# Will this change to a Trainium2 kernel pass its check?

The kernel runs 3 model parts in a row (f5, fnetb, gmlpl) on the 8 cores of one Trainium2 chip. It is written with Tile and Bass and kept as a source tree under src/, which a build step joins into one file. The check builds it, runs it in the instruction-level simulator with the race detector on, and compares the outputs with a reference. The source before the change passes.

## The change

~~~diff
--- a/src/f5/attend.py
+++ b/src/f5/attend.py
@@ -4,84 +4,111 @@
 from src.f5.proj import split
 from src.f5.qkv import values
 UNITS = [(h, th) for h in range(2) for th in range(2)]
-def maxima(k, unit, m, ring):
-    (h, th), nc = unit, k.nc
-    cut = slice(HALF * th + 128 * m, HALF * th + 128 * m + 128)
-    for j in range(2):
-        ps = ring.next()[:, 0, :HALF]
-        nc.tensor.matmul(ps, lhsT=k[f"f5.q{h}"][:, cut], rhs=k[f"f5.k{h}"][:, HALF * j : HALF * j + HALF], start=True, stop=True)
-        nc.vector.tensor_reduce(out=k["f5.max"][:, 2 * h + th, m, j : j + 1], in_=ps, axis=AX.X, op=ALU.max)
-def row(k, unit, ring):
-    (h, th), nc = unit, k.nc
-    at = 2 * h + th
-    nc.vector.tensor_reduce(out=k["f5.maxb"][:, at, :], in_=k["f5.max"][:, at, :, :], axis=AX.X, op=ALU.max)
-    ps = ring.next()
-    for m in range(3):
-        nc.tensor.matmul(
-            ps[64:65, 0, 128 * m : 128 * m + 128], lhsT=k["f5.maxb"][:, at, m : m + 1], rhs=k["c.idb"][:], start=True, stop=True
-        )
-    nc.scalar.copy(out=k[f"f5.q{h}"][64:65, HALF * th : HALF * th + HALF], in_=ps[64:65, 0, :HALF])
-def scores(k, unit, r, ring):
-    (h, th), nc = unit, k.nc
-    ps = ring.next()
-    for j in range(2):
-        keys = k[f"f5.k{h}"][:, 128 * (r + j) : 128 * (r + j) + 128]
-        nc.tensor.matmul(ps[:, j, :HALF], lhsT=keys, rhs=k[f"f5.q{h}"][:, HALF * th : HALF * th + HALF], start=True, stop=True)
-    k.tables.activate(k[f"f5.p{th}"][:, r : r + 2, :], ps[:, :, :HALF], ACT.Exp, scale=SCALE)
-def mix(k, unit, r, acc):
-    h, th = unit
-    for j in range(2):
-        k.nc.tensor.matmul(
-            acc, lhsT=k["f5.v"][:, r + j, h, :], rhs=k[f"f5.p{th}"][:, r + j, :], start=r + j == 0, stop=r + j == TILES - 1
-        )
-def halves(unit, acc):
-    return (acc[64 * x : 64 * x + 64, :] for x in ((0, 1) if unit[0] == 0 else (1, 0)))
-def place(unit):
-    h, th = unit
-    return slice(64 * h, 64 * h + 64), slice(HALF * th, HALF * th + HALF)
-def invert(k, unit, acc, step):
-    rec = k["f5.sum"][place(unit)]
-    if step == 0:
-        k.tables.activate(rec, [*halves(unit, acc)][1], ACT.Ln)
-    else:
-        k.tables.activate(rec, rec, ACT.Exp, scale=-1.0)
-def normalize(k, unit, acc):
-    at = place(unit)
-    k.nc.vector.tensor_tensor(out=k["f5.mix"][at], in0=[*halves(unit, acc)][0], in1=k["f5.sum"][at], op=ALU.mult)
+class Steps:
+    def __init__(self, k):
+        self.k, self.pipe = k, k.pipe
+        self.small = [k.arena.bank(b) for b in (0, 1)]
+        self.wide = [k.arena.bank(b, 2) for b in (4, 6)]
+        self.accs = [k.arena.bank(b) for b in (2, 3)]
+        self.free = {}
+        self.turns = [0, 0]
+        self.top, self.row_done, self.weighed, self.inverse = {}, {}, {}, {}
+    def tiles(self):
+        names = [f"f5.{n}{h}" for n in "qkp" for h in range(2)] + ["f5.v", "f5.max", "f5.maxb", "f5.sum", "f5.mix", "c.idb"]
+        return [*(self.k[n] for n in names), *self.small, *self.wide, *self.accs]
+    def bank(self, ring, which):
+        i = self.turns[which] % len(ring)
+        self.turns[which] += 1
+        self.pipe.wait("pe", self.free.get((which, i)))
+        return ring[i], (which, i)
+    def maxima(self, unit, m):
+        (h, th), k, pipe = unit, self.k, self.pipe
+        cut = slice(HALF * th + 128 * m, HALF * th + 128 * m + 128)
+        for j in range(2):
+            ps, key = self.bank(self.small, 0)
+            keys = k[f"f5.k{h}"][:, HALF * j : HALF * j + HALF]
+            pipe.wait("dve", pipe.mark("pe", k.nc.tensor.matmul(ps[:, 0, :HALF], lhsT=k[f"f5.q{h}"][:, cut], rhs=keys, start=True, stop=True)))
+            out = k["f5.max"][:, 2 * h + th, m, j : j + 1]
+            self.free[key] = self.top[unit] = pipe.mark("dve", k.nc.vector.tensor_reduce(out=out, in_=ps[:, 0, :HALF], axis=AX.X, op=ALU.max))
+    def row(self, unit):
+        (h, th), k, pipe = unit, self.k, self.pipe
+        at = 2 * h + th
+        pipe.wait("dve", self.top[unit])
+        small = k.nc.vector.tensor_reduce(out=k["f5.maxb"][:, at, :], in_=k["f5.max"][:, at, :, :], axis=AX.X, op=ALU.max)
+        ps, key = self.bank(self.small, 0)
+        pipe.wait("pe", pipe.mark("dve", small))
+        for m in range(3):
+            out = ps[64:65, 0, 128 * m : 128 * m + 128]
+            last = k.nc.tensor.matmul(out, lhsT=k["f5.maxb"][:, at, m : m + 1], rhs=k["c.idb"][:], start=True, stop=True)
+        pipe.wait("act", pipe.mark("pe", last))
+        copy = k.nc.scalar.copy(out=k[f"f5.q{h}"][64:65, HALF * th : HALF * th + HALF], in_=ps[64:65, 0, :HALF])
+        self.free[key] = self.row_done[unit] = pipe.mark("act", copy)
+    def scores(self, unit, r):
+        (h, th), k, pipe = unit, self.k, self.pipe
+        ps, key = self.bank(self.wide, 1)
+        pipe.wait("pe", self.row_done[unit])
+        for j in range(2):
+            keys = k[f"f5.k{h}"][:, 128 * (r + j) : 128 * (r + j) + 128]
+            last = k.nc.tensor.matmul(ps[:, j, :HALF], lhsT=keys, rhs=k[f"f5.q{h}"][:, HALF * th : HALF * th + HALF], start=True, stop=True)
+        pipe.wait("act", pipe.mark("pe", last), self.free.get(("p", th, r)))
+        exp = k.tables.activate(k[f"f5.p{th}"][:, r : r + 2, :], ps[:, :, :HALF], ACT.Exp, scale=SCALE)
+        self.free[key] = self.weighed[unit, r] = pipe.mark("act", exp)
+    def mix(self, unit, r):
+        (h, th), k, at = unit, self.k, 2 * unit[0] + unit[1]
+        self.pipe.wait("pe", self.weighed[unit, r], self.free.get(("acc", at % 2)) if r == 0 else None)
+        for j in range(2):
+            last = k.nc.tensor.matmul(
+                self.accs[at % 2][:, 0, :HALF], lhsT=k["f5.v"][:, r + j, h, :], rhs=k[f"f5.p{th}"][:, r + j, :],
+                start=r + j == 0, stop=r + j == TILES - 1,
+            )
+        self.free["p", th, r] = self.pipe.mark("pe", last)
+    def place(self, unit):
+        (h, th), acc = unit, self.accs[(2 * unit[0] + unit[1]) % 2][:, 0, :HALF]
+        at = slice(64 * h, 64 * h + 64), slice(HALF * th, HALF * th + HALF)
+        return at, acc[64 * h : 64 * h + 64, :], acc[64 - 64 * h : 128 - 64 * h, :]
+    def invert(self, unit, step):
+        k, pipe, (at, _, sums) = self.k, self.pipe, self.place(unit)
+        rec = k["f5.sum"][at]
+        pipe.wait("act", self.free["p", unit[1], 4] if step == 0 else self.inverse[unit])
+        inst = k.tables.activate(rec, sums, ACT.Ln) if step == 0 else k.tables.activate(rec, rec, ACT.Exp, scale=-1.0)
+        self.inverse[unit] = pipe.mark("act", inst)
+    def normalize(self, unit):
+        k, (at, values, _) = self.k, self.place(unit)
+        self.pipe.wait("dve", self.inverse[unit])
+        inst = k.nc.vector.tensor_tensor(out=k["f5.mix"][at], in0=values, in1=k["f5.sum"][at], op=ALU.mult)
+        self.free["acc", (2 * unit[0] + unit[1]) % 2] = self.pipe.mark("dve", inst)
+def prologue(k):
+    split(k)
+    ring = BankRing(k.arena, (2, 3, 6, 7))
+    for m in range(2, TILES):
+        values(k, m, ring)
 def run(k):
-    small, wide = BankRing(k.arena, (0, 1)), BankRing(k.arena, (4, 6), 2)
+    prologue(k)
+    steps = Steps(k)
     tiles = [(unit, m) for unit in UNITS for m in range(3)]
-    def ahead(i):
-        if i < len(tiles):
-            maxima(k, *tiles[i], small)
-    accs, steps, rest = {}, [(u, r) for u in range(4) for r in range(3)], BankRing(k.arena, (2, 3))
-    split(k)
-    for i in range(3):
-        ahead(i)
-        if i < 2:
-            values(k, 2 + i, rest)
-    row(k, UNITS[0], small)
-    values(k, 4, rest)
-    values(k, 5, rest)
-    ahead(3)
-    for i, (u, r) in enumerate(steps):
-        scores(k, UNITS[u], 2 * r, wide)
-        if r == 0:
-            accs[u] = k.arena.bank(2 + u % 2)[:, 0, :HALF]
-        ahead(4 + i)
-        if i:
-            v, s = steps[i - 1]
-            mix(k, UNITS[v], 2 * s, accs[v])
-        if r < 2 and u > 0:
-            invert(k, UNITS[u - 1], accs[u - 1], r)
-        if r == 1 and u < 3:
-            row(k, UNITS[u + 1], small)
-        if r == 2 and u > 0:
-            normalize(k, UNITS[u - 1], accs[u - 1])
-    mix(k, UNITS[3], 4, accs[3])
-    invert(k, UNITS[3], accs[3], 0)
-    invert(k, UNITS[3], accs[3], 1)
-    k.tables.swap(ACT.Sqrt)
-    normalize(k, UNITS[3], accs[3])
+    order = [(u, r) for u in range(4) for r in range(3)]
+    with k.pipe.section(steps.tiles()):
+        for tile in tiles[:3]:
+            steps.maxima(*tile)
+        steps.row(UNITS[0])
+        steps.maxima(*tiles[3])
+        for i, (u, r) in enumerate(order):
+            steps.scores(UNITS[u], 2 * r)
+            if 4 + i < len(tiles):
+                steps.maxima(*tiles[4 + i])
+            if i:
+                v, s = order[i - 1]
+                steps.mix(UNITS[v], 2 * s)
+            if u and r < 2:
+                steps.invert(UNITS[u - 1], r)
+            if r == 1 and u < 3:
+                steps.row(UNITS[u + 1])
+            if u and r == 2:
+                steps.normalize(UNITS[u - 1])
+        steps.mix(UNITS[3], 4)
+        steps.invert(UNITS[3], 0)
+        steps.invert(UNITS[3], 1)
+        k.tables.swap(ACT.Sqrt)
+        steps.normalize(UNITS[3])
     k.exchange.scatter([(k["f5.all"][:], k["f5.mix"][:], "R p (S t) -> S p R t")])
 
--- a/src/fnetb/norm.py
+++ b/src/fnetb/norm.py
@@ -7,7 +7,7 @@
     ps = k.arena.bank(5)[:, 0, :]
     nc.tensor.matmul(ps[:, 0:2], lhsT=k["c.avg"][:], rhs=st[:, 6:8], start=True, stop=True)
     nc.tensor.matmul(ps[:, 2:3], lhsT=k["c.dif"][:], rhs=st[:, 6:7], start=True, stop=True)
-    warm(k, 2.5, 7)
+    warm(k, 1.1, 7)
     nc.vector.tensor_copy(out=st[:, 9:11], in_=ps[:, 1:3])
     nc.vector.scalar_tensor_tensor(
         out=st[:, 11:12], in0=st[:, 10:11], scalar=st[:, 10:11], in1=st[:, 9:10], op0=ALU.mult, op1=ALU.add
--- a/src/gmlpl/inner.py
+++ b/src/gmlpl/inner.py
@@ -45,5 +45,4 @@
         accumulate(k, ps, [(W_U.view(k, t, 128 * m, 128), k["g.hT"][:, t, :]) for t in range(KD)])
         k.tables.activate(k["g.uT"][:, m, :], ps, ACT.Gelu_apprx_tanh, bias=column(k, "b_in0", m))
     k.tables.swap(ACT.Sqrt)
-    warm(k, 4.0, 4)
 
--- a/src/gmlpl/plan.py
+++ b/src/gmlpl/plan.py
@@ -8,9 +8,9 @@
     Slot("g.cols", (128, N_ROWS), F32, "fb.down0", "g.out"),
     Slot("g.wp", (128, 2, 256), BF16, "f5.proj", "fb.mix1"),
     Slot("g.wpT", (128, 2, 256), BF16, "fb.down0", "g.out"),
-    Slot("g.small", (1, 1024), F32, "f5.proj", "fb.mix1"),
-    Slot("g.smallb", (1, 1024), BF16, "f5.proj", "fb.mix1"),
-    Slot("g.ones", (128, 1), BF16, "fb.down0", "fb.mix1"),
+    Slot("g.small", (1, 1024), F32, "f5.proj", "g.in"),
+    Slot("g.smallb", (1, 1024), BF16, "f5.proj", "g.in"),
+    Slot("g.ones", (128, 1), BF16, "fb.down0", "g.in"),
     Slot("g.add", (128, KC, 256), F32, "fb.down0", "g.out"),
     Slot("g.bout", (128, 128), BF16, "f5.proj", "g.out"),
     Slot("g.x", (128, 2, 768), BF16, "fb.down0", "g.out"),
--- a/src/gmlpl/position.py
+++ b/src/gmlpl/position.py
@@ -15,11 +15,10 @@
         for s in range(2):
             transpose(k, ps[:, s, 128 * t : 128 * t + 128], wp[:, t, 128 * s : 128 * s + 128])
     nc.vector.tensor_copy(out=wpT[:], in_=ps)
-    added(k)
 def added(k):
     nc, small, raw = k.nc, k["g.small"], k["g.smallb"]
     nc.vector.memset(k["g.ones"][:], 1.0)
-    ps = k.arena.bank(5)
+    ps = k.arena.bank(3)
     for s in range(2):
         nc.tensor.matmul(ps[0:1, 0, :256], lhsT=k["g.ones"][:], rhs=k["g.wpT"][:, s, :], start=s == 0, stop=s == 1)
     nc.vector.tensor_copy(out=small[:, 768:1024], in_=ps[0:1, 0, :256])
@@ -27,7 +26,7 @@
     nc.vector.tensor_copy(out=small[:, 512:768], in_=raw[:, 512:768])
     ones = k["c.idf"][0:1, 0:1].broadcast_to([1, 128])
     for m in range(KC):
-        ps = k.arena.bank(7)
+        ps = k.arena.bank(m)
         nc.tensor.matmul(ps[:, 0, :256], lhsT=small[:, 128 * m : 128 * m + 128], rhs=small[:, 768:1024], start=True, stop=False)
         nc.tensor.matmul(ps[:, 0, :256], lhsT=ones, rhs=small[:, 512:768], start=False, stop=True)
         nc.vector.tensor_copy(out=k["g.add"][:, m, :], in_=ps[:, 0, :256])
--- a/src/schedule.py
+++ b/src/schedule.py
@@ -79,7 +79,7 @@
             fb_hand.again(k)
             k.exchange.ready(k["g.x"][:], k["fb.out"][:], k["f5.side"][:], k["f5.low"][:], sends=3)
             position.prepare(k)
-            warm(k, 3.0, 5)
+            warm(k, 3.5, 5)
         else:
             fb_norm.run(k, "b1", k["fb.x2"][:])
             fb_hand.leave(k)
@@ -94,6 +94,7 @@
     k.exchange.ready(k["g.parts"][:])
     outer.residual(k)
     inner.other_half(k)
+    position.added(k)
     outer.gate(k)
     outer.project(k)
     k.exchange.ready(k["g.out"][:])
~~~

## Review

The diff moves the end of the slots g.small, g.smallb and g.ones from fb.mix1 to g.in, and src/schedule.py now calls position.added after inner.other_half. Where in src/ are the stage names, the slots and the calls of position.added and the arena defined and used?

~~~text
$ grep -rnE '"g\.in"|g\.small|g\.ones|g\.add"|position\.|added\(|def bank|enter\(|stage\(|k\.pipe|class Pipe|class Arena' src
src/gmlpl/inner.py:20:        center(k, xn[:, j, :], x[:, j, :], st[:, 24:25], st[:, 26:27])
src/gmlpl/plan.py:4:    *W_U.slots("fb.mix1", "g.in"),
src/gmlpl/plan.py:5:    *W_V.slots("fb.mix1", "g.in"),
src/gmlpl/plan.py:11:    Slot("g.small", (1, 1024), F32, "f5.proj", "fb.mix1"),
src/gmlpl/plan.py:12:    Slot("g.smallb", (1, 1024), BF16, "f5.proj", "fb.mix1"),
src/gmlpl/plan.py:13:    Slot("g.ones", (128, 1), BF16, "fb.down0", "fb.mix1"),
src/gmlpl/plan.py:14:    Slot("g.add", (128, KC, 256), F32, "fb.down0", "g.out"),
src/gmlpl/plan.py:17:    Slot("g.x8", (128, 2, 1024), BF16, "g.in", "g.out"),
src/gmlpl/plan.py:18:    Slot("g.stat", (128, 2, 32), F32, "g.in", "g.out"),
src/gmlpl/plan.py:19:    Slot("g.xn", (128, 2, 768), BF16, "g.in", "g.in"),
src/gmlpl/plan.py:20:    Slot("g.hT", (128, KD, 256), BF16, "g.in", "g.in"),
src/gmlpl/plan.py:21:    Slot("g.v", (128, 2, CH), F32, "g.in", "g.out"),
src/gmlpl/plan.py:22:    Slot("g.uT", (128, KC, 256), BF16, "g.in", "g.out"),
src/gmlpl/plan.py:23:    Slot("g.bn", (128, 2, 6), F32, "g.in", "g.in"),
src/gmlpl/load.py:14:    pool.dma_start(out=k["g.smallb"][:, 0:CH], in_=ins["gmlpl_b_s0"][:].unsqueeze(0))
src/gmlpl/load.py:15:    pool.dma_start(out=k["g.smallb"][:, 512:768], in_=ins["gmlpl_b_pos0"].rearrange("t one -> one t"))
src/gmlpl/position.py:18:    added(k)
src/gmlpl/position.py:19:def added(k):
src/gmlpl/position.py:20:    nc, small, raw = k.nc, k["g.small"], k["g.smallb"]
src/gmlpl/position.py:21:    nc.vector.memset(k["g.ones"][:], 1.0)
src/gmlpl/position.py:24:        nc.tensor.matmul(ps[0:1, 0, :256], lhsT=k["g.ones"][:], rhs=k["g.wpT"][:, s, :], start=s == 0, stop=s == 1)
src/gmlpl/position.py:33:        nc.vector.tensor_copy(out=k["g.add"][:, m, :], in_=ps[:, 0, :256])
src/gmlpl/outer.py:13:        center(k, k["g.vn"][:, j, :], k["g.v"][:, j, :], st[:, j, 0:1], st[:, j, 2:3])
src/gmlpl/outer.py:19:            out=k["g.side"][:, m, :], in0=ps, scalar=column(k, "g_s0", m), in1=k["g.add"][:, m, :], op0=ALU.mult, op1=ALU.add
src/schedule.py:18:ORDER += [f"fb.{stage}{n}" for n in range(2) for stage in ("mix", "up", "down")] + ["g.in", "g.out", "end"]
src/schedule.py:24:        k.exchange, k.stream, k.tables, k.pipe = Exchange(k.tc), stream.Stream(k), Tables(k), pipeline.Pipeline(k)
src/schedule.py:56:    position.mask(k)
src/schedule.py:58:    fb_hand.enter(k)
src/schedule.py:75:        fb_ffn.enter(k)
src/schedule.py:81:            position.prepare(k)
src/common/norm.py:13:def center(k, out, x, mean, rs):
src/common/arena.py:47:class Arena:
src/common/arena.py:62:    def bank(self, first, count=1, dtype=F32):
src/common/pipeline.py:3:class Pipeline:
src/fnetb/hand.py:2:def enter(k):
src/fnetb/plan.py:14:    *[Slot(f"fb.x{n}", (128, 4, 768), BF16, first, last) for n, first, last in ((0, "f5.attend", "g.in"), (1, "f5.hand", "fb.mix1"))],
src/fnetb/plan.py:26:    Slot("fb.x2", (128, HALF), BF16, "fb.down0", "g.in"),
src/fnetb/ffn.py:6:def enter(k):
src/fnetb/ffn.py:13:        self.k, self.n, self.pipe = k, n, k.pipe
src/fnetb/ffn.py:55:    with k.pipe.section(steps.tiles()):
(51 lines in all)
~~~

The last result put the stage order in src/schedule.py, with ORDER built up to line 18 and the pipeline at line 24. What stands in src/schedule.py ahead of inner.other_half, position.added and outer.gate?

~~~text
$ cat -n src/schedule.py | sed -n '12,91p'
12	from src.fnetb import norm as fb_norm
13	from src.fnetb import plan as fb_plan
14	from src.gmlpl import inner, outer, position
15	from src.gmlpl import load as g_load
16	from src.gmlpl import plan as g_plan
17	ORDER = ["start", "f5.front", "f5.qkv", "f5.attend", "f5.proj", "f5.up", "f5.down", "f5.hand"]
18	ORDER += [f"fb.{stage}{n}" for n in range(2) for stage in ("mix", "up", "down")] + ["g.in", "g.out", "end"]
19	SLOTS = consts.SLOTS + bias.SLOTS + stream.SLOTS + plan.SLOTS + fb_plan.SLOTS + g_plan.SLOTS
20	ENGINES = {getattr(mybir.EngineType, name) for name in ("PE", "Activation", "DVE", "Pool", "SP")}
21	def run(k):
22	    with k.tc.sbuf_pool(name="arena", bufs=1) as sbuf, k.tc.psum_pool(name="banks", bufs=1) as psum:
23	        k.arena = Arena(sbuf, psum, SLOTS, ORDER)
24	        k.exchange, k.stream, k.tables, k.pipe = Exchange(k.tc), stream.Stream(k), Tables(k), pipeline.Pipeline(k)
25	        with k.tc.manual_schedule(engines=ENGINES):
26	            f5(k)
27	            fnetb(k)
28	            gmlpl(k)
29	def f5(k):
30	    consts.identity(k)
31	    load.first(k)
32	    k.exchange.ready(k["f5.modrows"][:])
33	    bias.clear(k)
34	    front.run(k)
35	    k.stream.pause(k["f5.modrows"][0:1, 0:1].bitcast(BF16))
36	    load.second(k)
37	    fb_load.cosines(k)
38	    load.biases(k)
39	    fb_load.biases(k)
40	    g_load.biases(k)
41	    load.small(k)
42	    qkv.run(k, BankRing(k.arena, range(7)))
43	    fb_load.rows(k)
44	    fb_load.vectors(k)
45	    attend.run(k)
46	    k.exchange.ready(k["fb.x0"][:], sends=2)
47	    proj.gate(k, 0, 0)
48	    proj.gate(k, 1, 2)
49	    warm(k, 2.5, 4)
50	    proj.run(k)
51	    k.stream.pause(k["f5.all"][0:1, 0, 0:1])
52	    fb_load.sines(k)
53	    fb_load.up(k, 0)
54	    fb_load.down(k, 0, 0)
55	    g_load.small(k)
56	    position.mask(k)
57	    ffn.run(k)
58	    fb_hand.enter(k)
59	    k.exchange.ready(k["fb.x1"][:], sends=2)
60	    fb_mix.prepare(k)
61	    fb_load.spread(k, 6)
62	    warm(k, 2.5, 5)
63	def fnetb(k):
64	    for n in range(2):
65	        fb_mix.run(k, n)
66	        k.stream.pause(k[f"fb.x{n}"][0:1, 0, 767:768])
67	        if n == 0:
68	            fb_load.down(k, 0, 1)
69	            fb_load.up(k, 1)
70	        else:
71	            fb_load.down(k, 1, 0)
72	            fb_load.down(k, 1, 1)
73	            g_load.weights(k)
74	        fb_norm.run(k, f"a{n}", k["fb.xa"][:], k["fb.res"][:], k["fb.bb"][:, n, :])
75	        fb_ffn.enter(k)
76	        fb_ffn.run(k, n)
77	        if n == 0:
78	            fb_norm.run(k, "b0", k["fb.x2"][:], k["fb.own"][:], k["fb.b_b0"][:])
79	            fb_hand.again(k)
80	            k.exchange.ready(k["g.x"][:], k["fb.out"][:], k["f5.side"][:], k["f5.low"][:], sends=3)
81	            position.prepare(k)
82	            warm(k, 3.0, 5)
83	        else:
84	            fb_norm.run(k, "b1", k["fb.x2"][:])
85	            fb_hand.leave(k)
86	            warm(k, 3.5, 5)
87	def gmlpl(k):
88	    first = inner.norm(k)
89	    fb_hand.gather(k, first)
90	    hand.gather(k, first)
91	    k.exchange.ready(k["g.bns"][:])
~~~

The grep placed Arena at line 47 and bank at line 62 of src/common/arena.py. How are slots with overlapping stage ranges placed, and does the arena guard a slot after its last stage?

~~~text
$ cat -n src/common/arena.py | sed -n '1,80p'
1	import random
2	from dataclasses import dataclass
3	from concourse import mybir
4	F32, BF16 = mybir.dt.float32, mybir.dt.bfloat16
5	SBUF_BYTES = 206 * 1024
6	BANK_BYTES = 2048
7	WIDTH = {F32: 4, BF16: 2}
8	@dataclass(frozen=True)
9	class Slot:
10	    name: str
11	    shape: tuple
12	    dtype: object
13	    first: str
14	    last: str
15	    @property
16	    def nbytes(self):
17	        size = WIDTH[self.dtype]
18	        for n in self.shape[1:]:
19	            size *= n
20	        return -(-size // 32) * 32
21	def pack(slots, index):
22	    at, done = {}, []
23	    for s in slots:
24	        lo, hi = index[s.first], index[s.last]
25	        spot = 0
26	        for a, b in sorted((a, b) for a, b, i, j in done if i <= hi and lo <= j):
27	            if spot + s.nbytes <= a:
28	                break
29	            spot = max(spot, b)
30	        if spot + s.nbytes > SBUF_BYTES:
31	            return None
32	        at[s.name] = spot
33	        done.append((spot, spot + s.nbytes, lo, hi))
34	    return at
35	def place(slots, order):
36	    index = {stage: i for i, stage in enumerate(order)}
37	    for i, stage in enumerate(order):
38	        live = sum(s.nbytes for s in slots if index[s.first] <= i <= index[s.last])
39	        assert live <= SBUF_BYTES, f"{stage} needs {live} bytes of {SBUF_BYTES}"
40	    for seed in range(400):
41	        noise = random.Random(seed)
42	        span = {s.name: (index[s.last] - index[s.first] + 1) * (1 + (noise.random() if seed else 0)) for s in slots}
43	        at = pack(sorted(slots, key=lambda s: (-span[s.name], -s.nbytes)), index)
44	        if at:
45	            return at
46	    raise AssertionError("no packing found: shorten the life of some slots")
47	class Arena:
48	    def __init__(self, sbuf, psum, slots, order):
49	        self.sbuf, self.psum = sbuf, psum
50	        self.slots = {s.name: s for s in slots}
51	        assert len(self.slots) == len(slots), "two slots have the same name"
52	        self.at = place(slots, order)
53	        self.live = {}
54	    def __getitem__(self, name):
55	        if name not in self.live:
56	            self.live[name] = self.fresh(name)
57	        return self.live[name]
58	    def fresh(self, name):
59	        s, flat = self.slots[name], name.replace(".", "_")
60	        self.live[name] = self.sbuf.tile(list(s.shape), s.dtype, name=flat, tag=flat, offset=self.at[name])
61	        return self.live[name]
62	    def bank(self, first, count=1, dtype=F32):
63	        name = f"bank{first}_{count}_{'f' if dtype == F32 else 'h'}"
64	        shape = [128, count, BANK_BYTES // WIDTH[dtype]]
65	        return self.psum.tile(shape, dtype, name=name, tag=name, offset=first * BANK_BYTES)
66	class BankRing:
67	    def __init__(self, arena, firsts, count=1):
68	        self.arena, self.firsts, self.count, self.turn = arena, list(firsts), count, 0
69	    def next(self, dtype=F32):
70	        first = self.firsts[self.turn % len(self.firsts)]
71	        self.turn += 1
72	        return self.arena.bank(first, self.count, dtype)
~~~

src/common/arena.py lines 21 to 46 pack slots by stage span, and lines 54 to 61 open a tile at first use without comparing stages. Which g slots start at g.out and so may lie on g.small, g.smallb or g.ones, which now end at g.in?

~~~text
$ cat -n src/gmlpl/plan.py | sed -n '1,45p'
1	from src.common.arena import BF16, F32, Slot
2	from src.gmlpl.config import CH, KC, KD, N_ROWS, W_OUT, W_U, W_V
3	SLOTS = [
4	    *W_U.slots("fb.mix1", "g.in"),
5	    *W_V.slots("fb.mix1", "g.in"),
6	    *W_OUT.slots("fb.mix1", "g.out"),
7	    Slot("g.rows", (32, 128), BF16, "f5.proj", "fb.mix1"),
8	    Slot("g.cols", (128, N_ROWS), F32, "fb.down0", "g.out"),
9	    Slot("g.wp", (128, 2, 256), BF16, "f5.proj", "fb.mix1"),
10	    Slot("g.wpT", (128, 2, 256), BF16, "fb.down0", "g.out"),
11	    Slot("g.small", (1, 1024), F32, "f5.proj", "fb.mix1"),
12	    Slot("g.smallb", (1, 1024), BF16, "f5.proj", "fb.mix1"),
13	    Slot("g.ones", (128, 1), BF16, "fb.down0", "fb.mix1"),
14	    Slot("g.add", (128, KC, 256), F32, "fb.down0", "g.out"),
15	    Slot("g.bout", (128, 128), BF16, "f5.proj", "g.out"),
16	    Slot("g.x", (128, 2, 768), BF16, "fb.down0", "g.out"),
17	    Slot("g.x8", (128, 2, 1024), BF16, "g.in", "g.out"),
18	    Slot("g.stat", (128, 2, 32), F32, "g.in", "g.out"),
19	    Slot("g.xn", (128, 2, 768), BF16, "g.in", "g.in"),
20	    Slot("g.hT", (128, KD, 256), BF16, "g.in", "g.in"),
21	    Slot("g.v", (128, 2, CH), F32, "g.in", "g.out"),
22	    Slot("g.uT", (128, KC, 256), BF16, "g.in", "g.out"),
23	    Slot("g.bn", (128, 2, 6), F32, "g.in", "g.in"),
24	    Slot("g.bns", (128, 2, 8, 6), F32, "fb.mix1", "g.out"),
25	    Slot("g.vn", (128, 2, CH), BF16, "g.out", "g.out"),
26	    Slot("g.side", (128, KC, 256), BF16, "g.out", "g.out"),
27	    Slot("g.gated", (128, KC, 256), BF16, "g.out", "g.out"),
28	    Slot("g.part", (128, 2, 1024), BF16, "g.out", "g.out"),
29	    Slot("g.parts", (128, 8, 2, 128), BF16, "fb.mix1", "g.out"),
30	    Slot("g.res", (128, 2, 128), F32, "g.out", "g.out"),
31	    Slot("g.y", (128, 2, 128), BF16, "g.out", "g.out"),
32	    Slot("g.out", (128, 2, 1024), BF16, "fb.mix1", "end"),
33	]
~~~

src/schedule.py lines 80 to 90 show what precedes g.bns, and the hunk puts position.added between inner.other_half and outer.gate. Which tiles do outer.residual and outer.gate open, and what do they do with banks?

~~~text
$ cat -n src/gmlpl/outer.py | sed -n '1,70p'
1	import concourse.bass as bass
2	from src.common.ctx import ALU
3	from src.common.norm import center, rstd
4	from src.common.pe import accumulate, warm
5	from src.gmlpl.config import KC, W_OUT
6	from src.gmlpl.inner import column
7	def gate(k):
8	    nc, st = k.nc, k["g.stat"]
9	    for j in range(2):
10	        nc.vector.bn_aggr(out=st[:, j, 0:2], in_=k["g.bns"][:, j, :, :])
11	    rstd(k, st[:, :, 2:3], st[:, :, 1:2], k["c.eps"][:, 1:2])
12	    for j in range(2):
13	        center(k, k["g.vn"][:, j, :], k["g.v"][:, j, :], st[:, j, 0:1], st[:, j, 2:3])
14	    warm(k, 1.2, 7)
15	    for m in range(KC):
16	        ps = k.arena.bank(m)[:, 0, :256]
17	        accumulate(k, ps, [(k["g.vn"][:, j, 128 * m : 128 * m + 128], k["g.wpT"][:, j, :]) for j in range(2)])
18	        nc.vector.scalar_tensor_tensor(
19	            out=k["g.side"][:, m, :], in0=ps, scalar=column(k, "g_s0", m), in1=k["g.add"][:, m, :], op0=ALU.mult, op1=ALU.add
20	        )
21	        nc.vector.tensor_tensor(out=k["g.gated"][:, m, :], in0=k["g.side"][:, m, :], in1=k["g.uT"][:, m, :], op=ALU.mult)
22	def project(k):
23	    nc, part, banks = k.nc, k["g.part"], [k.arena.bank(3 + i)[:, 0, :] for i in range(4)]
24	    for m in range(KC):
25	        for i, ps in enumerate(banks):
26	            j, n = divmod(i, 2)
27	            lhs, rhs = k["g.gated"][:, m, 128 * j : 128 * j + 128], W_OUT.view(k, m, 512 * n, 512)
28	            nc.tensor.matmul(ps, lhsT=lhs, rhs=rhs, start=m == 0, stop=m == KC - 1)
29	    for i, ps in enumerate(banks):
30	        j, n = divmod(i, 2)
31	        copy = nc.vector.tensor_copy if n else nc.scalar.copy
32	        copy(out=part[:, j, 512 * n : 512 * n + 512], in_=ps)
33	    k.exchange.scatter([(k["g.parts"][:], part[:], "R p j (S c) -> S p R j c")])
34	def residual(k):
35	    nc, x, x8 = k.nc, k["g.x"], k["g.x8"]
36	    nc.gpsimd.tensor_copy(out=x8[:, :, 0:768], in_=x[:])
37	    nc.gpsimd.tensor_copy(out=x8[:, :, 768:1024], in_=x[:, :, 0:256])
38	    shift = k["g.bout"][:].unsqueeze(1).broadcast_to([128, 2, 128])
39	    nc.gpsimd.tensor_tensor(out=k["g.res"][:], in0=x8[:, :, bass.ds(nc.gpsimd.partition_id() * 128, 128)], in1=shift, op=ALU.add)
40	def finish(k):
41	    ps = k.arena.bank(7)[:, 0, :256]
42	    accumulate(k, ps, [(k["c.idb"][:], k["g.parts"][:, r, :, :]) for r in range(8)])
43	    k.nc.vector.tensor_tensor(out=k["g.y"][:], in0=ps.rearrange("p (j c) -> p j c", j=2), in1=k["g.res"][:], op=ALU.add)
44	    k.exchange.gather([(k["g.out"][:], k["g.y"][:], "R p j c -> S p j (R c)")])
45	    k.nc.sync.dma_start(out=k.outs[2].rearrange("(j p) c -> p j c", p=128), in_=k["g.out"][:])
~~~

The first grep gave inner.py line 20 as a user of g.xn, and the hunk deletes a warm after the table swap there. Which banks and tiles does inner.other_half use just before position.added?

~~~text
$ cat -n src/gmlpl/inner.py | sed -n '1,50p'
1	from src.common import bias
2	from src.common.arena import BF16
3	from src.common.ctx import ACT, ALU
4	from src.common.norm import center, moments, rstd
5	from src.common.pe import accumulate, transpose, warm
6	from src.gmlpl.config import CH, KC, KD, ROWS, W_U, W_V
7	def column(k, name, i):
8	    at = ROWS[name][0] + i
9	    return k["g.cols"][:, at : at + 1]
10	def norm(k):
11	    nc, x, xn = k.nc, k["g.x"], k["g.xn"]
12	    banks = [k.arena.bank(b, 1, BF16)[:, 0, :].rearrange("p (c t) -> p c t", t=256) for b in range(3)]
13	    warm(k, 3.0, 5)
14	    for j in range(2):
15	        st = k["g.stat"][:, j, :]
16	        pieces = [x[:, j, 0:512], x[:, j, 512:768], x[:, j, 0:256]]
17	        done = moments(k, st[:, 24:26], st[:, 0:18].rearrange("p (c s) -> p c s", s=6), pieces)
18	        first = first if j else done
19	        rstd(k, st[:, 26:27], st[:, 25:26], k["c.eps"][:, 1:2])
20	        center(k, xn[:, j, :], x[:, j, :], st[:, 24:25], st[:, 26:27])
21	        for c in range(6):
22	            transpose(k, banks[c // 2][:, c % 2, 128 * j : 128 * j + 128], xn[:, j, 128 * c : 128 * c + 128])
23	    k.tables.swap(ACT.Gelu_apprx_tanh)
24	    warm(k, 1.0, 5)
25	    for t in (0, 6, 1, 7, 2, 3, 4, 5):
26	        c = t % 6
27	        src, gain, shift = banks[c // 2][:, c % 2, :], column(k, "g_a0", t), column(k, "b_a0", t)
28	        if c % 2:
29	            nc.scalar.activation(out=k["g.hT"][:, t, :], in_=src, func=ACT.Identity, scale=gain, bias=shift)
30	        else:
31	            nc.vector.tensor_scalar(out=k["g.hT"][:, t, :], in0=src, scalar1=gain, scalar2=shift, op0=ALU.mult, op1=ALU.add)
32	    return first
33	def gate_half(k):
34	    nc, v = k.nc, k["g.v"]
35	    for j in range(2):
36	        ps = k.arena.bank(3 + j)[:, 0, :CH]
37	        pairs = [(k["g.hT"][:, t, 128 * j : 128 * j + 128], W_V.view(k, t, 0, CH)) for t in range(KD)]
38	        accumulate(k, ps, [bias.pair(k, "g.v", 128, 0, CH)] + pairs)
39	        k.tables.activate(v[:, j, :], ps, ACT.Gelu_apprx_tanh)
40	        nc.vector.bn_stats(out=k["g.bn"][:, j, :], in_=v[:, j, :])
41	    k.exchange.gather([(k["g.bns"][:], k["g.bn"][:], "R p j s -> S p j R s")])
42	def other_half(k):
43	    for m in range(KC):
44	        ps = k.arena.bank(5 + m)[:, 0, :256]
45	        accumulate(k, ps, [(W_U.view(k, t, 128 * m, 128), k["g.hT"][:, t, :]) for t in range(KD)])
46	        k.tables.activate(k["g.uT"][:, m, :], ps, ACT.Gelu_apprx_tanh, bias=column(k, "b_in0", m))
47	    k.tables.swap(ACT.Sqrt)
48	    warm(k, 4.0, 4)
~~~

plan.py line 30 starts g.res at g.out, while outer.py line 39 writes g.res in outer.residual, which the hunk shows ahead of inner.other_half and position.added. Hazards: g.res on g.small, g.smallb or g.ones; banks in added; waits in the attend section; the shortened warms. Which other slots and sizes decide the packing?

~~~text
$ grep -rnE 'Slot\(f?"[^g]|\.slots\(|def slots|^SLOTS|^N_ROWS|^W_[A-Z0-9_]+ ?=|^[A-Z_, ]*(HALF|TILES|KD|KC|CH|KF|FF)[A-Z_, ]* = | = Weight|^ROWS' src
src/gmlpl/config.py:3:CH = H // 8
src/gmlpl/config.py:4:KD = D // 128
src/gmlpl/config.py:5:KC = CH // 128
src/gmlpl/config.py:6:W_U = Matrix("g.wu", KD, CH)
src/gmlpl/config.py:7:W_V = Matrix("g.wv", KD, CH)
src/gmlpl/config.py:8:W_OUT = Matrix("g.wout", KC, D)
src/gmlpl/config.py:15:ROWS = {"g_a0": (0, 8), "b_a0": (8, 8), "g_s0": (16, 3), "b_s0": (19, 3), "b_in0": (22, 3)}
src/gmlpl/config.py:16:N_ROWS = 25
src/gmlpl/plan.py:3:SLOTS = [
src/gmlpl/plan.py:4:    *W_U.slots("fb.mix1", "g.in"),
src/gmlpl/plan.py:5:    *W_V.slots("fb.mix1", "g.in"),
src/gmlpl/plan.py:6:    *W_OUT.slots("fb.mix1", "g.out"),
src/schedule.py:19:SLOTS = consts.SLOTS + bias.SLOTS + stream.SLOTS + plan.SLOTS + fb_plan.SLOTS + g_plan.SLOTS
src/common/bias.py:2:ROWS = {}
src/common/bias.py:3:SLOTS = [Slot("c.bias", (128, 4096), BF16, "start", "end")]
src/common/stream.py:3:SLOTS = [Slot("c.tick", (1, 16), BF16, "start", "end")]
src/common/consts.py:3:SLOTS = [
src/common/consts.py:4:    Slot("c.idf", (128, 128), F32, "start", "end"),
src/common/consts.py:5:    Slot("c.idb", (128, 128), BF16, "start", "end"),
src/common/consts.py:6:    Slot("c.zero", (128, 512), BF16, "start", "end"),
src/common/consts.py:7:    Slot("c.turn", (128, 128), BF16, "start", "f5.qkv"),
src/common/consts.py:8:    Slot("c.eps", (128, 2), F32, "start", "end"),
src/common/consts.py:9:    Slot("c.half", (2, 128), BF16, "start", "f5.hand"),
src/common/consts.py:10:    Slot("c.avg", (128, 128), F32, "start", "end"),
src/common/consts.py:11:    Slot("c.dif", (128, 128), F32, "start", "end"),
src/common/weights.py:11:    def slots(self, first, last, later=None):
src/common/weights.py:13:        return [Slot(f"{self.name}{s}", shape, BF16, (later or first) if 2 * s >= n else first, last) for s in range(n)]
src/fnetb/config.py:3:OWN, HALF = 64, 384
src/fnetb/config.py:4:KD, KH = D // 128, H // 128
src/fnetb/config.py:6:W_COS = Matrix("fb.cosd", KD, D)
src/fnetb/config.py:7:W_SIN = Matrix("fb.sind", KD, D)
src/fnetb/config.py:8:W_UP = [Matrix(f"fb.wup{n}.", KD, H) for n in range(2)]
src/fnetb/config.py:9:W_DOWN = [Matrix(f"fb.wdown{n}.", KH, D) for n in range(2)]
src/fnetb/plan.py:3:SLOTS = [
src/fnetb/plan.py:4:    *W_COS.slots("f5.qkv", "fb.mix1"),
src/fnetb/plan.py:5:    *W_SIN.slots("f5.proj", "fb.mix1"),
src/fnetb/plan.py:6:    Slot("fb.ct", (128, 512), BF16, "f5.attend", "f5.hand"),
src/fnetb/plan.py:7:    Slot("fb.cst", (128, 4, 128), BF16, "f5.down", "fb.mix1"),
src/fnetb/plan.py:8:    Slot("fb.vec", (2, 10, HALF), BF16, "f5.attend", "f5.hand"),
src/fnetb/plan.py:9:    *[Slot(f"fb.{v}_{n}", (128, HALF), BF16, "f5.down", "fb.down1") for v in "gb" for n in NORMS],
(122 lines in all)
~~~

The grep gave the c slots whole and stopped at its limit inside src/fnetb/plan.py, so the list is not complete; src/gmlpl/config.py gives three row columns for g_s0. Which fb slots, with which spans, compete for the space that g.small, g.smallb, g.ones and g.res take?

~~~text
$ cat -n src/fnetb/plan.py | sed -n '1,45p'
1	from src.common.arena import BF16, F32, Slot
2	from src.fnetb.config import HALF, KD, NORMS, W_COS, W_DOWN, W_SIN, W_UP
3	SLOTS = [
4	    *W_COS.slots("f5.qkv", "fb.mix1"),
5	    *W_SIN.slots("f5.proj", "fb.mix1"),
6	    Slot("fb.ct", (128, 512), BF16, "f5.attend", "f5.hand"),
7	    Slot("fb.cst", (128, 4, 128), BF16, "f5.down", "fb.mix1"),
8	    Slot("fb.vec", (2, 10, HALF), BF16, "f5.attend", "f5.hand"),
9	    *[Slot(f"fb.{v}_{n}", (128, HALF), BF16, "f5.down", "fb.down1") for v in "gb" for n in NORMS],
10	    *W_UP[0].slots("f5.proj", "fb.up0"),
11	    *W_DOWN[0].slots("f5.up", "fb.down0", "fb.mix0"),
12	    *W_UP[1].slots("fb.mix0", "fb.up1"),
13	    *W_DOWN[1].slots("fb.mix1", "fb.down1"),
14	    *[Slot(f"fb.x{n}", (128, 4, 768), BF16, first, last) for n, first, last in ((0, "f5.attend", "g.in"), (1, "f5.hand", "fb.mix1"))],
15	    Slot("fb.own", (128, HALF), F32, "f5.hand", "fb.mix1"),
16	    Slot("fb.ab", (128, KD, 128), BF16, "fb.mix0", "fb.mix1"),
17	    Slot("fb.z", (128, HALF), F32, "fb.mix0", "fb.down1"),
18	    Slot("fb.stat", (128, 16), F32, "fb.mix0", "fb.down1"),
19	    Slot("fb.xg", (128, HALF), F32, "fb.mix0", "fb.down1"),
20	    Slot("fb.xa", (128, HALF), BF16, "fb.mix0", "fb.down1"),
21	    Slot("fb.res", (128, HALF), F32, "fb.mix0", "fb.down1"),
22	    Slot("fb.bb", (128, 2, HALF), F32, "f5.down", "fb.down1"),
23	    Slot("fb.x1T", (128, 3, 128), BF16, "fb.mix0", "fb.up1"),
24	    Slot("fb.hid", (128, 3, 512), BF16, "fb.up0", "fb.up1"),
25	    Slot("fb.hidT", (128, 12, 128), BF16, "fb.up0", "fb.down1"),
26	    Slot("fb.x2", (128, HALF), BF16, "fb.down0", "g.in"),
27	    Slot("fb.out", (128, 2, 768), BF16, "fb.mix1", "g.out"),
28	]
~~~

The same grep stopped before any slot of the f5 part, which src/schedule.py line 19 adds as plan.SLOTS. Which f5 slots, with which sizes and spans, enter the packing of src/common/arena.py lines 21 to 46?

~~~text
$ cat -n src/f5/plan.py | sed -n '1,60p'
1	from src.common.arena import BF16, F32, Slot
2	from src.f5.config import HALF, KD, KH, OWN, T, TILES, W_DOWN, W_MOD, W_O, W_UP
3	SLOTS = [
4	    Slot("f5.cond", (KD, 128), BF16, "start", "f5.front"),
5	    Slot("f5.urows", (KH, 128), BF16, "f5.front", "f5.qkv"),
6	    Slot("f5.bup", (128, KH), F32, "f5.qkv", "f5.down"),
7	    Slot("f5.ccols", (128, KD), F32, "start", "f5.front"),
8	    Slot("f5.rows", (64, 128), BF16, "start", "f5.front"),
9	    Slot("f5.cols", (128, 64), F32, "f5.front", "f5.qkv"),
10	    *W_MOD.slots("start", "f5.front"),
11	    *[Slot(f"f5.x{q}", (128, 1024), BF16, "start", "f5.front") for q in range(TILES)],
12	    Slot("f5.wqkv", (128, 3, KD, 128), BF16, "start", "f5.qkv"),
13	    Slot("f5.cs", (128, 2, TILES, 32), BF16, "start", "f5.front"),
14	    Slot("f5.own", (OWN, 1024), BF16, "f5.front", "f5.proj"),
15	    *W_O.slots("f5.qkv", "f5.proj"),
16	    *W_UP.slots("f5.qkv", "f5.up"),
17	    *W_DOWN.slots("f5.qkv", "f5.down"),
18	    Slot("f5.silu", (128, 3, KD), F32, "f5.front", "f5.front"),
19	    Slot("f5.silub", (128, KD), BF16, "f5.front", "f5.front"),
20	    Slot("f5.modrow", (1, 768), F32, "f5.front", "f5.front"),
21	    Slot("f5.modrows", (48, 128), F32, "start", "f5.front"),
22	    Slot("f5.mod", (128, 48), F32, "f5.front", "f5.down"),
23	    Slot("f5.scale", (128, 2, KD), F32, "f5.front", "f5.up"),
24	    Slot("f5.shiftb", (128, KD), BF16, "f5.front", "f5.qkv"),
25	    Slot("f5.gate", (OWN, 2, 1024), F32, "f5.proj", "f5.down"),
26	    Slot("f5.two", (128, 2, 2, KD), BF16, "f5.qkv", "f5.proj"),
27	    Slot("f5.stat", (128, TILES, 24), F32, "f5.front", "f5.front"),
28	    Slot("f5.xn", (128, 3, 1024), BF16, "f5.front", "f5.front"),
29	    Slot("f5.hT", (128, KD, T), BF16, "f5.front", "f5.attend"),
30	    Slot("f5.spread", (128, TILES, 2, 128), BF16, "f5.front", "f5.front"),
31	    Slot("f5.cosT", (128, 2, T), BF16, "f5.front", "f5.qkv"),
32	    Slot("f5.wf", (128, 3, KD, 128), BF16, "f5.qkv", "f5.attend"),
33	    Slot("f5.bqkv", (128, 3), F32, "f5.qkv", "f5.attend"),
34	    Slot("f5.bv", (128, 128), F32, "f5.qkv", "f5.attend"),
35	    Slot("f5.raw", (128, 2, T), BF16, "f5.qkv", "f5.qkv"),
36	    Slot("f5.rot", (128, 2, 2, HALF), BF16, "f5.qkv", "f5.qkv"),
37	    Slot("f5.q0", (128, T), BF16, "start", "f5.attend"),
38	    Slot("f5.q1", (128, T), BF16, "start", "f5.attend"),
39	    Slot("f5.k0", (128, T), BF16, "start", "f5.attend"),
40	    Slot("f5.k1", (128, T), BF16, "start", "f5.attend"),
41	    Slot("f5.v", (128, TILES, 2, 128), BF16, "start", "f5.attend"),
42	    Slot("f5.max", (128, 4, 3, 2), F32, "f5.attend", "f5.attend"),
43	    Slot("f5.maxb", (128, 4, 3), BF16, "f5.attend", "f5.attend"),
44	    Slot("f5.p0", (128, TILES, HALF), BF16, "f5.attend", "f5.attend"),
45	    Slot("f5.p1", (128, TILES, HALF), BF16, "f5.attend", "f5.attend"),
46	    Slot("f5.sum", (128, T), F32, "f5.attend", "f5.attend"),
47	    Slot("f5.mix", (128, T), BF16, "f5.attend", "f5.proj"),
48	    Slot("f5.all", (128, 8, OWN), BF16, "f5.front", "f5.proj"),
49	    Slot("f5.t", (OWN, 1024), F32, "f5.proj", "f5.down"),
50	    Slot("f5.xa", (OWN, 1024), F32, "f5.proj", "f5.down"),
51	    Slot("f5.stat2", (OWN, 24), F32, "f5.proj", "f5.up"),
52	    Slot("f5.xn2", (OWN, 1024), BF16, "f5.proj", "f5.up"),
53	    Slot("f5.h2T", (128, KD, OWN), BF16, "f5.up", "f5.up"),
54	    Slot("f5.hidT", (128, KH, OWN), BF16, "f5.up", "f5.down"),
55	    Slot("f5.y", (OWN, 1024), BF16, "f5.down", "g.in"),
56	    Slot("f5.side", (128, 4, 256), BF16, "fb.down0", "g.out"),
57	    Slot("f5.low", (128, 2, 1024), BF16, "fb.down0", "g.out"),
58	]
~~~

The grep showed Matrix.slots at src/common/weights.py lines 11 to 13, without the shape, and configs that depend on D and H. What are D, H and TILES, the slot shape of a Matrix, and the values of NORMS?

~~~text
$ grep -rnE '^[A-Z_, ]*\b(D|H|TILES|NORMS|KH|HEADS|HALF)\b[A-Z_, ]* = |shape = |range\(s\)|n = |-\(-|Matrix\(|class Matrix|self\.(name|k|rows|cols|n|width|name, self)[a-z_., ]* = |: (str|int)$' src
src/gmlpl/config.py:2:T, D, H = 256, 1024, 3072
src/gmlpl/config.py:6:W_U = Matrix("g.wu", KD, CH)
src/gmlpl/config.py:7:W_V = Matrix("g.wv", KD, CH)
src/gmlpl/config.py:8:W_OUT = Matrix("g.wout", KC, D)
src/gmlpl/inner.py:11:    nc, x, xn = k.nc, k["g.x"], k["g.xn"]
src/gmlpl/outer.py:26:            j, n = divmod(i, 2)
src/gmlpl/outer.py:30:        j, n = divmod(i, 2)
src/common/arena.py:10:    name: str
src/common/arena.py:13:    first: str
src/common/arena.py:14:    last: str
src/common/arena.py:20:        return -(-size // 32) * 32
src/common/arena.py:42:        span = {s.name: (index[s.last] - index[s.first] + 1) * (1 + (noise.random() if seed else 0)) for s in slots}
src/common/arena.py:64:        shape = [128, count, BANK_BYTES // WIDTH[dtype]]
src/common/arena.py:68:        self.arena, self.firsts, self.count, self.turn = arena, list(firsts), count, 0
src/common/stream.py:6:        self.k, self.turn = k, 0
src/common/tables.py:11:        self.k, self.current = k, None
src/common/rows.py:3:        n = vec.shape[0] // 128
src/common/consts.py:26:    nc, turn = k.nc, k["c.turn"]
src/common/weights.py:4:class Matrix:
src/common/weights.py:5:    name: str
src/common/weights.py:6:    tiles: int
src/common/weights.py:7:    columns: int
src/common/weights.py:12:        shape, n = (128, 2, self.columns), self.count
src/common/pe.py:8:    n = in_.shape[0]
src/common/pipeline.py:5:        self.k, self.count, self.seen = k, {}, {}
src/common/pipeline.py:9:        done, self.count, self.seen = {}, dict.fromkeys(ENGINES, 0), {}
src/fnetb/config.py:2:T, D, H = 512, 768, 3072
src/fnetb/config.py:3:OWN, HALF = 64, 384
src/fnetb/config.py:4:KD, KH = D // 128, H // 128
src/fnetb/config.py:6:W_COS = Matrix("fb.cosd", KD, D)
src/fnetb/config.py:7:W_SIN = Matrix("fb.sind", KD, D)
src/fnetb/config.py:8:W_UP = [Matrix(f"fb.wup{n}.", KD, H) for n in range(2)]
src/fnetb/config.py:9:W_DOWN = [Matrix(f"fb.wdown{n}.", KH, D) for n in range(2)]
src/fnetb/config.py:10:NORMS = ("a0", "b0", "a1", "b1")
src/fnetb/ffn.py:13:        self.k, self.n, self.pipe = k, n, k.pipe
src/fnetb/ffn.py:15:        self.turn = [k.arena.bank(b, 1, BF16) for b in (6, 7)]
src/fnetb/load.py:32:            n = int(name[-1])
src/build.py:27:        n = todo.pop()
src/build.py:45:        self.name, self.text = name, path_of(name).read_text()
src/build.py:48:        self.names, self.modules, self.drop, self.edits, self.strong, self.futures = {}, {}, [], [], set(), []
(51 lines in all)
~~~

The f5 and fb lists and D and H of two parts are printed; f5's H and TILES are not. In the seed 0 order g.small takes 17472-21568, and g.res, placed after g.side and g.gated, likely 20544-21568 inside it. What do src/f5/config.py and its Matrix sizes say, which decide whether seed 0 packs at all?

~~~text
$ grep -rnE = src/f5/config.py
2:T, D, HEADS, HD, H = 768, 1024, 16, 64, 2048
3:KD, KH = D // 128, H // 128
4:TILES = T // 128
5:OWN = T // 8
6:SEG = (4, 5, 0, 1, 2, 3)
7:SCALE = 0.125
8:HALF = T // 2
9:W_MOD = Matrix("f5.wmod", KD, 768)
10:W_O = Matrix("f5.wo", KD, D)
11:W_UP = Matrix("f5.wup", KD, H)
12:W_DOWN = Matrix("f5.wdown", KH, D)
13:SHIFT1, SCALE1, GATE1, SHIFT2, SCALE2, GATE2 = range(6)
14:SHARDS = {
~~~

src/f5/config.py gives H 2048 and TILES 6, so seed 0 likely packs, with g.res inside g.small. outer.py line 39 opens g.res before position.py line 20 opens g.small, and line 43 reads g.res later. Does a new tile over a live one wait for its last reader, or go stale?

~~~text
$ grep -rnE '[Dd]eadlock|[Rr]eleas(e|ed|es).*(tile|slot|read|access)|(tile|slot|pool).*[Rr]eleas|overlap.*(tile|slot|offset)|(tile|slot|offset).*overlap|stale|use.after' docs
(library or docs, not printed)
~~~

The docs answer it: docs/trainium-docs/programming-models/02-tile.md says at line 48 that the first write of a tile placed by offset is held until earlier-written tiles sharing bytes with it have been used for the last time, shows at line 246 one release per tile that depends on all its accessors, and says at line 206, of a manual_schedule region (whose order holds for the engines it lists), that the compile stops with a deadlock where an instruction waits for a slot of a pool which is freed by nothing but a later instruction of its own engine. What does the check report for g.small and g.res? The attend waits and the shortened warms stay open.

## Verdict

1. The change ends g.small, g.smallb and g.ones at g.in and runs position.added after outer.residual and inner.other_half. Before, added ran inside position.prepare, ahead of both.
2. Offsets at seed 0 of src/common/arena.py: span-17 slots end at 11072, fb.x0 (6144) at 17216, g.bout (256) at 17472, g.small (4096) at 21568, g.smallb (2048) at 23616. Worked by hand, seed 0 likely packs, so this is no memory refusal.
3. At g.out the bytes of fb.x0, g.small and g.smallb count as free. g.part takes 11072-15168, g.vn 15168-16704, g.side 17472-19008, g.gated 19008-20544, and g.res 20544-21568, inside g.small.
4. outer.py line 39 writes g.res in residual, before position.py first writes g.small (columns 768 to 1024). outer.py line 43 reads g.res later, on nc.vector.
5. Per the Tile page, g.small's first write, on nc.vector, waits for the release of g.res, which needs line 43. Line 43 also reads the bank that line 42 fills from g.parts, which project makes from g.gated, which gate makes with g.add, which added computes from g.small. That is a cycle, and both ends are nc.vector instructions.
6. The banks in added are opened by arena.bank per use, and Tile's waits likely cover them. The attend section's hand-set waits and the shorter warms were not closed by read lines; they are weighed as open and less likely. The cycle weighs most.

Forecast: deadlock.

## The check

~~~text
tile_stack_f5_fnetb_gmlpl.py: 40 modules, 1363 lines
E   concourse.bass_interp.DeadlockException: Deadlock detected!
E   Tile g_small_2415 (needed by I-2421, InstTensorCopy from src/gmlpl/position.py:24) is waiting for a slot of tag 'g_small' (without tag= or offset=, a tile's tag is its name) of pool 'arena' (bufs=1); live tiles on the bytes of that tag's free slots: g_res_2379.
E   If tiles on the same bytes must be live at the same time, give one of them other bytes, for example with offset= or a larger ring window.
Core 0 deadlocked waiting for tile slot g_small_2415 (space=SB, bytes=524288, tag=Some("g_small_arena_97")) in I-2421
(cores stuck: [0]; every core's waits and its program are in check.log)
1 failed
~~~

## Finding the cause

The check answered that g_small, needed at src/gmlpl/position.py line 24, waits for bytes held by live g_res, as worked out; it says nothing of the attend waits or the warms. In which order does src/schedule.py now call residual, added, gate, project and finish, and is another g.out slot opened before added?

~~~text
$ cat -n src/schedule.py | sed -n '86,104p'
86	            warm(k, 3.5, 5)
87	def gmlpl(k):
88	    first = inner.norm(k)
89	    fb_hand.gather(k, first)
90	    hand.gather(k, first)
91	    k.exchange.ready(k["g.bns"][:])
92	    hand.store_next(k)
93	    inner.gate_half(k)
94	    k.exchange.ready(k["g.parts"][:])
95	    outer.residual(k)
96	    inner.other_half(k)
97	    position.added(k)
98	    outer.gate(k)
99	    outer.project(k)
100	    k.exchange.ready(k["g.out"][:])
101	    fb_hand.store(k)
102	    hand.store(k)
103	    outer.finish(k)
~~~

The lines show residual at 95, added at 97 and finish at 103 of src/schedule.py. Of the g.out slots read in src/gmlpl/outer.py, g.res in residual is the one opened ahead of line 97. Does a g.res slot that starts at g.in, where it is first written, let the scheduler open g.small and finish the run?

The message says that g_small, first written at src/gmlpl/position.py line 24, waits for bytes that the live tile g_res holds. The slot g.res is declared for g.out alone, but outer.residual, src/schedule.py line 95, writes it before position.added, line 97, and outer.finish, line 103, reads it last. The slot g.small ends before g.out, at fb.mix1 before the change and at g.in now, so src/common/arena.py lines 21 to 46 take its bytes as free at g.out, and here g.res was put on them. The first write of g.small on nc.vector then waits for the release of g.res, which needs the nc.vector instruction of finish, later on the same engine. The line of the change that set it off is likely position.added(k) after residual; the new span of g.small may have had a part in the placement.

~~~diff
--- a/src/gmlpl/plan.py
+++ b/src/gmlpl/plan.py
@@ -27,7 +27,7 @@
     Slot("g.gated", (128, KC, 256), BF16, "g.out", "g.out"),
     Slot("g.part", (128, 2, 1024), BF16, "g.out", "g.out"),
     Slot("g.parts", (128, 8, 2, 128), BF16, "fb.mix1", "g.out"),
-    Slot("g.res", (128, 2, 128), F32, "g.out", "g.out"),
+    Slot("g.res", (128, 2, 128), F32, "g.in", "g.out"),
     Slot("g.y", (128, 2, 128), BF16, "g.out", "g.out"),
     Slot("g.out", (128, 2, 1024), BF16, "fb.mix1", "end"),
 ]
~~~

With g.res declared from g.in, the packing keeps it off g.small, g.smallb and g.ones, so the build's cycle should go away. The kernel likely then builds and passes; a fault in the attend section's hand-set waits, which were not read, is the remaining risk.

~~~text
tile_stack_f5_fnetb_gmlpl.py: 40 modules, 1363 lines
Relative error of output 0 in the simulator: 2.487e-03
Relative error of output 1 in the simulator: 3.924e-03
Relative error of output 2 in the simulator: 5.605e-03
1 passed
~~~

## Why

The changed kernel stopped at the build: g_small, first written at src/gmlpl/position.py line 24, waited for bytes held by live g_res. The change moved position.added behind outer.residual, which writes g.res, while src/gmlpl/plan.py declared g.res for g.out alone and ended g.small at g.in, so the packing could give both the same bytes. The last read of g.res, in outer.finish, comes after position.added and also needs its result, through g.add, g.gated and g.parts: a cycle. Starting g.res at g.in, with the change otherwise kept, made the check pass. The runs do not separate the moved call from g.small's longer span.

Here the build failed when g.small, on bytes of g.res, was first written between the first write and the last read of g.res; the check passed with position.added before outer.residual, and with g.res declared from g.in.

Read before the verdict: src/schedule.py:12-91, src/common/arena.py:1-80, src/gmlpl/plan.py:1-45, src/gmlpl/outer.py:1-70, src/gmlpl/inner.py:1-50, src/fnetb/plan.py:1-45, src/f5/plan.py:1-60.
